# Will this change to a Trainium2 kernel pass its check?

The kernel runs 3 model parts in a row (sana, mpt1b, qwenmoe) on the 8 cores of one Trainium2 chip. It is written with Tile and Bass and kept as a source tree under src/, which a build step joins into one file. The check builds it, runs it in the instruction-level simulator with the race detector on, and compares the outputs with a reference. The source before the change passes.

## The change

~~~diff
--- a/src/mpt1b/loads.py
+++ b/src/mpt1b/loads.py
@@ -6,10 +6,10 @@
     return w.rearrange("(t p) n -> p t n", p=P)
 def pairs_of(w):
     return w.rearrange("(c p j) n -> p c (j n)", c=8, j=2)
-def attention(kit):
+def attention(kit, after):
     live, ins = kit.live, kit.ins
     live["wqkv_m"] = w = kit.mem.place("wqkv_m", [P, 3, cfg.STEPS, cfg.OWN], BF16)
-    kit.stream.load(w, [(w[:, j].rearrange("p (c j) n -> p c (j n)", j=2), pairs_of(ins[f"mpt1b_w_{x}"])) for j, x in enumerate("qkv")])
+    kit.stream.load(w, [(w[:, j].rearrange("p (c j) n -> p c (j n)", j=2), pairs_of(ins[f"mpt1b_w_{x}"])) for j, x in enumerate("qkv")], after=after)
 def projection(kit, after):
     kit.live["wo_m"] = wo = kit.mem.place("wo_m", [P, cfg.STEPS, cfg.OWN], BF16)
     kit.stream.load(wo, [(wo[:], steps_of(kit.ins["mpt1b_w_o"]))], after=after)
--- a/src/mpt1b/mlp.py
+++ b/src/mpt1b/mlp.py
@@ -29,20 +29,23 @@
         live["hidT_m"][i] = kit.mem.place("hidT_m", [P, cfg.HIDDEN // P, P], BF16)
     out = transpose.blocks(kit, [hid[:, 512 * half + t:512 * (half + 1):4] for t in range(4)], "tr2")
     evac.copy(kit, live["hidT_m"][i][:, half * 4:half * 4 + 4, :], out[:], "dve")
-def down(kit, i):
+def down(kit, i, chunks):
     live, mem = kit.live, kit.mem
-    part = mem.place("part_m", [P, cfg.WIDTH], BF16)
-    for c in range(4):
+    if chunks[0] == 0:
+        live["part_m"][i] = mem.place("part_m", [P, cfg.WIDTH], BF16)
+    part = live["part_m"][i]
+    for c in chunks:
         bank = mem.bank("mm", [P, 512])
         at = slice(c * 512, (c + 1) * 512)
         matmul.add_up(kit.nc, bank[:], [(live["hidT_m"][i][:, s, :], live["wdn_m"][s][:, at]) for s in range(8)])
         evac.copy(kit, part[:, at], bank[:], "act" if c % 2 else "dve")
-    kit.exchange.send((live["recv_m"][i][:], part[:], "R p (S f) -> S p R f", None), form="rearrange")
+    if chunks[-1] == 3:
+        kit.exchange.send((live["recv_m"][i][:], part[:], "R p (S f) -> S p R f", None), form="rearrange")
 def finish(kit, i):
     live, mem, nc = kit.live, kit.mem, kit.nc
     bank = mem.bank("one", [P, cfg.OWN])
     matmul.add_up(nc, bank[:], [(live["ident"][:], live["recv_m"][i][:, c, :]) for c in range(8)])
-    mine = mem.place("y0", [P, cfg.OWN], BF16)
+    mine = mem.place("y1", [P, cfg.OWN], BF16)
     nc.vector.tensor_tensor(mine[:], bank[:], live["x1_m"][i][:], op=ALU.add)
     spread = lambda ap: ap.rearrange("p (c n) -> p c n", c=8)
     moves = [(spread(live["y1"][i * P:(i + 1) * P]), mine[:], "R p f -> S p R f", None)]
--- a/src/mpt1b/order.py
+++ b/src/mpt1b/order.py
@@ -2,7 +2,7 @@
 from src.common.kit import ACT, BF16, F32, P
 from src.mpt1b import attention as att, config as cfg, mlp
 HALF = range(0, 8), range(8, 16)
-def attention(kit, next_load):
+def attention(kit, next_load, fill):
     live, mem = kit.live, kit.mem
     live["mix_m"] = mix = mem.place("mixall_m", [P, cfg.TILES, cfg.STEPS, P], BF16)
     live["h2_m"] = h2 = mem.place("h2all_m", [P, cfg.TILES, cfg.STEPS, P], BF16)
@@ -21,6 +21,7 @@
         att.qkv(kit, 2, HALF[0])
         att.scores(kit, 1)
         att.qkv(kit, 2, HALF[1])
+        next_load(kit)
         att.turn_qk(kit, 2)
         att.values(kit, 1)
         att.scores(kit, 2)
@@ -31,47 +32,52 @@
         mlp.statistics(kit, 0)
         mlp.project(kit, 2)
         mlp.normalize(kit, 0)
-        next_load(kit, live["turned"])
+        fill(kit, range(0, 3))
         mlp.statistics(kit, 1)
         mlp.normalize(kit, 1)
+        fill(kit, range(3, 6))
         mlp.statistics(kit, 2)
         mlp.normalize(kit, 2)
-def products(kit, shared, send, later, fill):
+        fill(kit, range(6, 8))
+def products(kit, shared, send, store, later):
     live, mem = kit.live, kit.mem
-    live |= {"hid_m": {}, "hidT_m": {}}
+    live |= {"hid_m": {}, "hidT_m": {}, "part_m": {}}
     live["recv_m"] = {i: mem.place("recv_m", [P, 8, cfg.OWN], BF16) for i in range(cfg.TILES)}
     live["y1"] = kit.nc.dram_tensor("y1_all", [cfg.TILES * P, cfg.WIDTH], BF16)
+    rows_in, qkv, output, scores, values, project, finish = later
     with kit.exchange.block("out", [*(x[:] for x in live["recv_m"].values()), live["y1"][:, :], *shared], 11):
         mlp.up(kit, 0, 0)
         mlp.up(kit, 0, 1)
         mlp.turn(kit, 0, 0)
         mlp.up(kit, 1, 0)
         mlp.turn(kit, 0, 1)
-        fill(kit, range(0, 4))
-        mlp.down(kit, 0)
-        fill(kit, range(4, 8))
+        mlp.down(kit, 0, range(4))
         mlp.up(kit, 1, 1)
         mlp.turn(kit, 1, 0)
+        mlp.finish(kit, 0)
+        mlp.turn(kit, 1, 1)
+        mlp.down(kit, 1, range(4))
         send(kit, 0)
-        mlp.finish(kit, 0)
-        send(kit, 1)
+        rows_in(kit)
         mlp.up(kit, 2, 0)
-        mlp.turn(kit, 1, 1)
-        later[0](kit)
-        mlp.down(kit, 1)
-        later[1](kit)
+        qkv(kit)
         mlp.up(kit, 2, 1)
         mlp.turn(kit, 2, 0)
+        mlp.finish(kit, 1)
+        send(kit, 1)
+        output(kit)
+        mlp.turn(kit, 2, 1)
+        mlp.down(kit, 2, range(0, 2))
+        scores(kit)
+        mlp.down(kit, 2, range(2, 4))
         send(kit, 2)
-        mlp.finish(kit, 1)
-        send(kit, 3)
-        later[2](kit)
-        mlp.turn(kit, 2, 1)
-        mlp.down(kit, 2)
-        later[3](kit)
+        values(kit)
+        project(kit)
         mlp.store(kit, 0)
         mlp.store(kit, 1)
         mlp.finish(kit, 2)
+        send(kit, 3)
+        store(kit)
         mlp.store(kit, 2)
-        later[4](kit)
+        finish(kit)
 
--- a/src/mpt1b/plan.py
+++ b/src/mpt1b/plan.py
@@ -4,7 +4,7 @@
     "kT_m": ("outer", 10112, 1536, 1), "v_m": ("outer", 11648, 1536, 1), "qk_m": ("outer", 13184, 1024, 2),
     "qT_m": ("outer", 15232, 512, 2), "mixed_m": ("outer", 16256, 512, 2),
     "s_m": ("outer", 20224, 1536, 2), "soft_e": ("outer", 23296, 768, 2), "soft_p": ("outer", 24832, 768, 2), "pT_m": ("outer", 26368, 768, 2),
-    "gap": ("outer", 27904, 1536, 1),
+    "gap": ("outer", 27904, 1536, 1), "y1": ("outer", 28416, 512, 3),
     "hT_m": ("early", 18432, 12288, 1), "mixall_m": ("acts", 0, 12288, 1), "h2all_m": ("acts", 12288, 12288, 1), "alibi": ("acts", 55296, 3072, 1),
     "hid_m": ("acts", 24576, 2048, 2), "hidT_m": ("acts", 28672, 2048, 3), "part_m": ("acts", 0, 4096, 2), "recv_m": ("proj", 16384, 4096, 3),
 }
--- a/src/qwenmoe/attention.py
+++ b/src/qwenmoe/attention.py
@@ -45,26 +45,29 @@
         nc.vector.tensor_tensor(b[:], second, sin, op=ALU.mult)
         nc.vector.tensor_tensor(out[:, :, at], a[:], b[:], op=op)
     return out
-def attend(kit):
+def scores(kit):
     live, mem, nc = kit.live, kit.mem, kit.nc
     n = cfg.PAIRS
-    s = mem.bank("mm", [P, cfg.PAST + 1])[:n]
+    s = mem.bank("one", [P, cfg.PAST + 1])[:n]
     matmul.add_up(nc, s, [(live["diag_q"][:, j, :], live["kT_q"][:, j, :]) for j in range(n)])
-    p, new = softmax.rows(kit, s, n, ("qe_q", "qp_q"), cfg.SCALE, keep=cfg.PAST)
+    live["p_q"] = softmax.rows(kit, s, n, ("qe_q", "qp_q"), cfg.SCALE, keep=cfg.PAST)
+def values(kit):
+    live, mem, nc = kit.live, kit.mem, kit.nc
+    n, (p, new) = cfg.PAIRS, live["p_q"]
     bank = transpose.blocks(kit, [p[:, t * P:(t + 1) * P] for t in (0, 1)], "tr2")
     pT = mem.place("pT_q", [P, 2, n], BF16)
     evac.copy(kit, pT[:], bank[:, :, 0:n], "act")
     own = mem.place("own_q", [n, n], BF16)
     nc.vector.tensor_scalar(own[:], live["ident"][0:n, 0:n], new, None, op0=ALU.mult)
-    spread = mem.bank("mm", [P, n])
-    nc.tensor.matmul(spread[:], lhsT=live["ones"][0:n, :], rhs=own[:], start=True, stop=True)
-    mix = mem.bank("mm", [P, n])
+    both = mem.bank("one", [P, 2, n])
+    spread, mix = both[:, 0, :], both[:, 1, :]
+    nc.tensor.matmul(spread, lhsT=live["ones"][0:n, :], rhs=own[:], start=True, stop=True)
     for j in range(n):
         matmul.add_up(nc, mix[:, j:j + 1], [(live["v_q"][j][:, t, :], pT[:, t, j:j + 1]) for t in (0, 1)])
     part = mem.place("new_q", [P, n], F32)
-    nc.vector.tensor_tensor(part[:], live["vT_q"][:], spread[:], op=ALU.mult)
+    nc.vector.tensor_tensor(part[:], live["vT_q"][:], spread, op=ALU.mult)
     live["mixT_q"] = mixT = mem.place("mixT_q", [P, n], BF16)
-    nc.vector.tensor_tensor(mixT[:], mix[:], part[:], op=ALU.add)
+    nc.vector.tensor_tensor(mixT[:], mix, part[:], op=ALU.add)
 def project(kit):
     live, mem, nc = kit.live, kit.mem, kit.nc
     b = cfg.SEQS
@@ -74,13 +77,15 @@
         at = slice(c * 512, (c + 1) * 512)
         matmul.add_up(nc, bank[:b], [(live["mixT_q"][:, h * b:(h + 1) * b], live["wo_q"][:, h, at]) for h in (0, 1)])
         evac.copy(kit, part[:, at], bank[:b], "act" if c % 2 else "dve")
-    parts = live["parts_q"]
-    kit.exchange.send((parts[:], part, "R p f -> S (R p) f", None))
+    kit.exchange.send((live["parts_q"][:], part, "R p f -> S (R p) f", None))
+def finish(kit):
+    live, mem, nc = kit.live, kit.mem, kit.nc
+    b = cfg.SEQS
     out = mem.place("y2_q", [b, cfg.WIDTH], BF16)
     for c in range(4):
         bank = mem.bank("mm", [P, 512])
         at = slice(c * 512, (c + 1) * 512)
-        matmul.add_up(nc, bank[:b], [(live["ident"][0:cfg.ROWS, 1:cfg.ROWS:2], live["x_q"][:, at]), (live["pick"][:], parts[:, at])])
+        matmul.add_up(nc, bank[:b], [(live["ident"][0:cfg.ROWS, 1:cfg.ROWS:2], live["x_q"][:, at]), (live["pick"][:], live["parts_q"][:, at])])
         evac.copy(kit, out[:, at], bank[:b], "act" if c % 2 else "dve")
     nc.sync.dma_start(out=kit.outs[2][:, :], in_=out[:])
 def begin(kit):
--- a/src/sana/mlp.py
+++ b/src/sana/mlp.py
@@ -14,7 +14,7 @@
     spans = [slice(64, P) if s == 14 else slice(0, P) for s in range(cfg.STEPS)]
     matmul.add_up(kit.nc, bank[:], [(live["mix_all"][at, i, s, :], live["wo"][at, s, :]) for s, at in enumerate(spans)])
     live["x1"][i] = x1 = mem.place("x1", [P, cfg.OWN], F32)
-    kit.nc.vector.tensor_tensor(x1[:], bank[:], live["xb"][:, i, :], op=ALU.add)
+    live["projected"] = kit.nc.vector.tensor_tensor(x1[:], bank[:], live["xb"][:, i, :], op=ALU.add)
     rows.send_stats(kit, x1[:], live["stat"][i][:])
 def add_ones(kit, every):
     kit.nc.gpsimd.memset(every[ONES:ONES + 1, :, 16, :], 1.0)
--- a/src/sana/order.py
+++ b/src/sana/order.py
@@ -1,7 +1,7 @@
 from src.common import consts, evac
 from src.common.kit import ACT, BF16, F32, P
 from src.sana import config as cfg, heads, ln_in, loads, mlp
-def first_half(kit, next_load):
+def first_half(kit):
     loads.begin(kit)
     loads.row_load(kit, 0, kit.nc.scalar)
     consts.identity(kit)
@@ -33,7 +33,6 @@
             own_columns = loads.own_columns(kit, ("g_m", "b_m"))
             loads.row_share(kit, "wup", "sana_w_mup", "sana_b_mup")
             loads.row_share(kit, "wdn", "sana_w_mdown", "sana_b_mdown")
-            next_load(kit)
         if i > 0:
             heads.keys_values_out(kit, i - 1)
         heads.keys_values(kit, i)
@@ -46,7 +45,7 @@
     live["stat"] = {i: mem.place("stat_all", [P, 8, 6], F32) for i in cfg.ORDER}
     mlp.add_ones(kit, live["h2_all"])
     return [live["mix_all"][:], live["h2_all"][:], *(x[:] for x in live["stat"].values())]
-def mixes(kit, columns):
+def mixes(kit, columns, next_load):
     a, b, c, d = cfg.ORDER
     heads.keys_values_out(kit, cfg.TILES - 1)
     with kit.exchange.block("mix", buffers(kit), 12):
@@ -58,7 +57,7 @@
             (heads.mix, a), (heads.turn_queries, b), (heads.queries, c), (heads.send_mix, a),
             (heads.mix, b), (heads.turn_queries, c), (heads.queries, d), (heads.send_mix, b),
             (heads.mix, c), (heads.turn_queries, d), (heads.send_mix, c), (heads.mix, d), (heads.send_mix, d),
-            (mlp.residual, columns), (mlp.project, a), (mlp.project, b), (mlp.statistics, a), (mlp.project, c), (mlp.normalize, a), (mlp.statistics, b),
+            (mlp.residual, columns), (mlp.project, a), (next_load, "projected"), (mlp.project, b), (mlp.statistics, a), (mlp.project, c), (mlp.normalize, a), (mlp.statistics, b),
             (mlp.project, d), (mlp.normalize, b), (mlp.up, a), (mlp.statistics, c), (mlp.normalize, c),
             (mlp.up, b), (mlp.statistics, d), (mlp.normalize, d),
         ):
--- a/src/schedule.py
+++ b/src/schedule.py
@@ -9,23 +9,22 @@
     with kit.tc.manual_schedule(engines=ENGINES):
         stages(kit)
 def stages(kit):
-    columns = [sana.first_half(kit, mpt_loads.attention)]
+    columns = [sana.first_half(kit)]
     columns += consts.columns(kit, mpt_loads.columns(kit.ins) + qwen_loads.columns(kit.ins)), mpt_loads.slopes(kit)
-    sana.mixes(kit, columns)
+    sana.mixes(kit, columns, lambda kit, name: mpt_loads.attention(kit, kit.live[name]))
     sana.products(kit, mpt_attention.begin(kit), (mpt_attention.statistics, mpt_attention.normalize))
     mpt_loads.projection(kit, kit.live["turned"])
     mpt_loads.mlp_up(kit)
-    mpt.attention(kit, mpt_loads.mlp_down)
+    mpt.attention(kit, lambda kit: qwen_loads.cached(kit, "k"), qwen_loads.turn_keys)
+    mpt_loads.mlp_down(kit, kit.live["turned"])
     shared = qwen.begin(kit)
     kit.live["y0"] = y0 = kit.nc.dram_tensor("y0_all", [sana_config.ROWS, sana_config.WIDTH], BF16)
-    qwen_loads.cached(kit, "k")
     qwen_loads.projections(kit)
-    mpt.products(kit, [*shared, y0[:, :]], send_y0, [qwen.ln_in, qwen.qkv, first_output, qwen.attend, qwen.project], qwen_loads.turn_keys)
+    qwen_loads.cached(kit, "v")
+    mpt.products(kit, [*shared, y0[:, :]], send_y0, store_y0, (qwen.ln_in, qwen.qkv, qwen_loads.output, qwen.scores, qwen.values, qwen.project, qwen.finish))
 def send_y0(kit, i):
     sana_mlp.send_y0(kit, i)
-def first_output(kit):
-    qwen_loads.cached(kit, "v")
-    qwen_loads.output(kit)
+def store_y0(kit):
     for i in range(sana_config.TILES):
         sana_mlp.store(kit, i)
 
~~~

## Review

The change adds a plan entry "y1", moves some loads earlier and others later, and reorders sends. Which files make up src/, so that the memory, exchange and stream code can be opened?

~~~text
$ wc -l src/*
    1 src/NAME
  206 src/build.py
   61 src/common/arena.py
   44 src/common/consts.py
   19 src/common/evac.py
   20 src/common/exchange.py
   21 src/common/kit.py
    4 src/common/matmul.py
   19 src/common/norm.py
   27 src/common/rows.py
   17 src/common/softmax.py
   30 src/common/stream.py
    7 src/common/transpose.py
   19 src/main.py
   70 src/mpt1b/attention.py
   10 src/mpt1b/config.py
   34 src/mpt1b/loads.py
   54 src/mpt1b/mlp.py
   76 src/mpt1b/order.py
   10 src/mpt1b/plan.py
   92 src/qwenmoe/attention.py
    9 src/qwenmoe/config.py
   35 src/qwenmoe/loads.py
    9 src/qwenmoe/plan.py
   11 src/sana/config.py
   67 src/sana/heads.py
   23 src/sana/ln_in.py
   83 src/sana/loads.py
   57 src/sana/mlp.py
   79 src/sana/order.py
    9 src/sana/plan.py
   30 src/schedule.py
 1253 total
~~~

The listing names 32 files, with src/common/arena.py the likely home of memory placement. How does arena.py place a named tile, and what does it do about overlap between names?

~~~text
$ cat -n src/common/arena.py | sed -n '1,61p'
1	from concourse import mybir
2	BYTES = {mybir.dt.float32: 4, mybir.dt.bfloat16: 2, mybir.dt.int32: 4}
3	TOTAL = 212858
4	SIZES = (
5	    ("const", 2048),
6	    ("small", 2048),
7	    ("outer", 30336),
8	    ("proj", 32896),
9	    ("up", 32768),
10	    ("early", 32768),
11	    ("acts", 58368),
12	    ("rows", 8128),
13	    ("turn", 12736),
14	)
15	COMMON = {
16	    "ident": ("const", 0, 256, 1), "mask": ("const", 256, 256, 1), "ones": ("const", 512, 256, 1), "rows": ("const", 768, 256, 1),
17	    "block_cols": ("const", 1024, 160, 1), "cols": ("const", 1184, 160, 1), "cols_raw": ("small", 1600, 96, 1), "spare": ("const", 1408, 4, 1), "power": ("const", 1376, 4, 1),
18	    "stats": ("small", 1696, 128, 2), "mv": ("small", 256, 32, 4), "rstd": ("small", 384, 32, 4), "spread": ("small", 512, 32, 4),
19	    "stat_own": ("small", 640, 32, 4), "stat_all": ("rows", 6784, 192, 7),
20	    "soft_top": ("small", 1344, 32, 2), "soft_sum": ("small", 1408, 32, 2), "soft_inv": ("small", 1472, 32, 2), "soft_kept": ("small", 1536, 32, 2),
21	    "x1": ("rows", 0, 1120, 4), "y0": ("rows", 4480, 576, 4),
22	    "turned": ("turn", 0, 768, 3), "normal": ("turn", 2304, 576, 3),
23	}
24	BANK = 2048
25	BANKS = {
26	    "k": (0, 2), "v": (2, 2), "q": (0, 2), "nd": (2, 2),
27	    "mm": (0, 4), "tr": (4, 4),
28	    "ab": (0, 2), "c": (2, 1), "pv": (3, 1), "s": (4, 2), "tr2": (6, 2),
29	    "one": (4, 2), "keys": (6, 2),
30	}
31	class Arena:
32	    def __init__(self, ctx, tc, *plans):
33	        first, at = {}, 0
34	        for name, size in SIZES:
35	            first[name], at = at, at + size
36	        assert at <= TOTAL, at
37	        limit = dict(SIZES)
38	        self.spans = {}
39	        for plan in (COMMON, *plans):
40	            for name, (region, offset, size, slots) in plan.items():
41	                assert name not in self.spans and offset + (-(-size // 32) * 32) * slots <= limit[region], name
42	                self.spans[name] = (first[region] + offset, size, slots)
43	        self.pool = ctx.enter_context(tc.sbuf_pool(name="arena", bufs=1))
44	        self.psum = ctx.enter_context(tc.psum_pool(name="banks", bufs=1))
45	    def place(self, name, shape, dtype):
46	        at, size, slots = self.spans[name]
47	        need = BYTES[dtype]
48	        for n in shape[1:]:
49	            need *= n
50	        assert need <= size, (name, need, size)
51	        return self.pool.tile(list(shape), dtype, name=name, tag=name, offset=at, bufs=slots)
52	    def bank(self, kind, shape, dtype=mybir.dt.float32):
53	        first, slots = BANKS[kind]
54	        whole = self.psum.tile([128, BANK // BYTES[dtype]], dtype, name=kind, tag=kind, offset=first * BANK, bufs=slots)
55	        return shaped(whole, shape)
56	def shaped(whole, shape):
57	    n = 1
58	    for x in shape[1:]:
59	        n *= x
60	    part = whole[:shape[0], 0:n]
61	    return part if len(shape) == 2 else part.rearrange("p (a b) -> p a b", b=shape[2])
~~~

Lines 45 to 56 of arena.py place each name at a fixed offset with a slot count, with no assert there on overlaps between names; the outer region has 30336 bytes. What does the mpt1b plan hold around outer bytes 28416 to 29952 in the source?

~~~text
$ cat -n src/mpt1b/plan.py | sed -n '1,10p'
1	SPANS = {
2	    "wqkv_m": ("proj", 0, 24576, 1), "wo_m": ("proj", 24576, 8192, 1), "wdn_m": ("early", 0, 8192, 4), "wup_m": ("up", 0, 8192, 4),
3	    "slope": ("const", 1440, 8, 1), "slope_raw": ("const", 1472, 4, 1),
4	    "kT_m": ("outer", 10112, 1536, 1), "v_m": ("outer", 11648, 1536, 1), "qk_m": ("outer", 13184, 1024, 2),
5	    "qT_m": ("outer", 15232, 512, 2), "mixed_m": ("outer", 16256, 512, 2),
6	    "s_m": ("outer", 20224, 1536, 2), "soft_e": ("outer", 23296, 768, 2), "soft_p": ("outer", 24832, 768, 2), "pT_m": ("outer", 26368, 768, 2),
7	    "gap": ("outer", 27904, 1536, 1),
8	    "hT_m": ("early", 18432, 12288, 1), "mixall_m": ("acts", 0, 12288, 1), "h2all_m": ("acts", 12288, 12288, 1), "alibi": ("acts", 55296, 3072, 1),
9	    "hid_m": ("acts", 24576, 2048, 2), "hidT_m": ("acts", 28672, 2048, 3), "part_m": ("acts", 0, 4096, 2), "recv_m": ("proj", 16384, 4096, 3),
10	}
~~~

arena.py showed that regions are shared by every plan. Which qwenmoe tiles lie in which regions and offsets?

~~~text
$ cat -n src/qwenmoe/plan.py | sed -n '1,9p'
1	SPANS = {
2	    "wqkv_q": ("outer", 0, 24576, 1), "diag_q": ("outer", 24576, 2048, 1), "brow_q": ("outer", 26624, 1536, 1), "turn_q": ("outer", 28160, 256, 1),
3	    "v_q": ("proj", 0, 8192, 2), "kT_q": ("acts", 36864, 16448, 1), "k_q": ("proj", 0, 8192, 2), "wo_q": ("up", 0, 8192, 1),
4	    "parts_q": ("proj", 28672, 4096, 1), "x_q": ("acts", 8192, 4096, 1), "pick": ("const", 1504, 32, 1),
5	    "h_q": ("turn", 0, 4096, 1), "y2_q": ("turn", 4096, 4096, 1), "hT_q": ("turn", 8192, 512, 1), "vrow_q": ("turn", 8704, 512, 1),
6	    "turned_q": ("turn", 9216, 1024, 1), "turn_a": ("turn", 10240, 1024, 1), "turn_b": ("turn", 11264, 1024, 1),
7	    "vT_q": ("turn", 12288, 128, 1), "pT_q": ("turn", 12416, 128, 1), "own_q": ("turn", 12544, 64, 1), "new_q": ("turn", 12608, 128, 1),
8	    "mixT_q": ("const", 1600, 64, 1), "qe_q": ("turn", 8192, 514, 1), "qp_q": ("turn", 8736, 514, 1), "part_q": ("turn", 0, 4096, 1),
9	}
~~~

The plans show k_q and v_q at proj 0 to 16384, wqkv_m at proj 0 to 24576, recv_m at proj 16384 to 28672, and turn_q ending at outer 28416, where the new y1 begins. Which tiles and engines do up, turn, down, finish and store of mpt1b use in the source?

~~~text
$ cat -n src/mpt1b/mlp.py | sed -n '1,54p'
1	from src.common import evac, matmul, norm, rows, transpose
2	from src.common.kit import ACT, ALU, BF16, F32, P
3	from src.mpt1b import config as cfg
4	def project(kit, i):
5	    live, mem = kit.live, kit.mem
6	    bank = mem.bank("one", [P, cfg.OWN])
7	    matmul.add_up(kit.nc, bank[:], [(live["mix_m"][:, i, s, :], live["wo_m"][:, s, :]) for s in range(cfg.STEPS)])
8	    live["x1_m"][i] = x1 = mem.place("x1", [P, cfg.OWN], F32)
9	    kit.nc.vector.tensor_tensor(x1[:], bank[:], live["y0_own"][i + cfg.FIRST][:, 0:cfg.OWN], op=ALU.add)
10	    rows.send_stats(kit, x1[:], live["stat_m"][i][:])
11	def statistics(kit, i):
12	    kit.live["ln2_m"][i] = norm.finish(kit, kit.live["stat_m"][i][:], cfg.EPS)
13	def normalize(kit, i):
14	    live = kit.live
15	    h = rows.normalized(kit, live["x1_m"][i][:], live["ln2_m"][i])
16	    rows.turn_and_send(kit, h[:], live["h2_m"][:, i], "tr2", live["g_m_m"], pairs=True)
17	def up(kit, i, half):
18	    live = kit.live
19	    at = slice(half * 512, (half + 1) * 512)
20	    if half == 0:
21	        live["hid_m"][i] = kit.mem.place("hid_m", [P, cfg.HIDDEN], BF16)
22	    bank = kit.mem.bank("mm", [P, 512])
23	    matmul.add_up(kit.nc, bank[:], [(live["h2_m"][:, i, s, :], live["wup_m"][s][:, at]) for s in range(cfg.STEPS)])
24	    return kit.nc.scalar.activation(live["hid_m"][i][:, at], bank[:], ACT.Gelu_apprx_tanh)
25	def turn(kit, i, half):
26	    live = kit.live
27	    hid = live["hid_m"][i]
28	    if half == 0:
29	        live["hidT_m"][i] = kit.mem.place("hidT_m", [P, cfg.HIDDEN // P, P], BF16)
30	    out = transpose.blocks(kit, [hid[:, 512 * half + t:512 * (half + 1):4] for t in range(4)], "tr2")
31	    evac.copy(kit, live["hidT_m"][i][:, half * 4:half * 4 + 4, :], out[:], "dve")
32	def down(kit, i):
33	    live, mem = kit.live, kit.mem
34	    part = mem.place("part_m", [P, cfg.WIDTH], BF16)
35	    for c in range(4):
36	        bank = mem.bank("mm", [P, 512])
37	        at = slice(c * 512, (c + 1) * 512)
38	        matmul.add_up(kit.nc, bank[:], [(live["hidT_m"][i][:, s, :], live["wdn_m"][s][:, at]) for s in range(8)])
39	        evac.copy(kit, part[:, at], bank[:], "act" if c % 2 else "dve")
40	    kit.exchange.send((live["recv_m"][i][:], part[:], "R p (S f) -> S p R f", None), form="rearrange")
41	def finish(kit, i):
42	    live, mem, nc = kit.live, kit.mem, kit.nc
43	    bank = mem.bank("one", [P, cfg.OWN])
44	    matmul.add_up(nc, bank[:], [(live["ident"][:], live["recv_m"][i][:, c, :]) for c in range(8)])
45	    mine = mem.place("y0", [P, cfg.OWN], BF16)
46	    nc.vector.tensor_tensor(mine[:], bank[:], live["x1_m"][i][:], op=ALU.add)
47	    spread = lambda ap: ap.rearrange("p (c n) -> p c n", c=8)
48	    moves = [(spread(live["y1"][i * P:(i + 1) * P]), mine[:], "R p f -> S p R f", None)]
49	    if i == 0:
50	        moves.insert(0, (spread(live["x_q"][:]), mine[0:live["x_q"].shape[0], :], "R p f -> S p R f", None))
51	    kit.exchange.send(*moves)
52	def store(kit, i):
53	    at = slice(i * P, (i + 1) * P)
54	    kit.nc.sync.dma_start(out=kit.outs[1][at, :], in_=kit.live["y1"][at, :])
~~~

Lines 32 to 54 of mpt1b/mlp.py show part_m, recv_m and the "y0" tile in finish. The later steps of qwenmoe are interleaved with these. Which tiles and banks do the qwenmoe steps read and write, and where do they send?

~~~text
$ cat -n src/qwenmoe/attention.py | sed -n '1,80p'
1	from src.common import evac, matmul, norm, softmax, transpose
2	from src.common.kit import ALU, BF16, F32, P
3	from src.qwenmoe import config as cfg
4	def ln_in(kit):
5	    live, mem, nc = kit.live, kit.mem, kit.nc
6	    x = live["x_q"][:]
7	    stat = norm.stats(kit, x, cfg.STAT_CHUNKS, mem.place("stats", [P, 5, 6], F32)[0:cfg.ROWS, 0:cfg.STAT_CHUNKS, :])
8	    _, rstd = norm.finish(kit, stat, cfg.EPS, rms=True)
9	    h = mem.place("h_q", [P, cfg.WIDTH], BF16)[0:cfg.ROWS, :]
10	    nc.vector.tensor_scalar(h, x, rstd, None, op0=ALU.mult)
11	    live["hT_q"] = hT = mem.place("hT_q", [P, cfg.STEPS, cfg.SEQS], BF16)
12	    for first in (0, 8):
13	        bank = transpose.blocks(kit, [h[:, s::cfg.STEPS] for s in range(first, first + 8)], "tr2")
14	        gain = live["g_a_q"][:, first:first + 8].unsqueeze(2).to_broadcast([P, 8, cfg.SEQS])
15	        nc.vector.tensor_tensor(hT[:, first:first + 8, :], bank[:, :, 1:cfg.ROWS:2], gain, op=ALU.mult)
16	def qkv(kit):
17	    live, mem, nc = kit.live, kit.mem, kit.nc
18	    n, b = cfg.OWN, cfg.SEQS
19	    hT, w, bias, one = live["hT_q"], live["wqkv_q"], live["brow_q"], live["ones"][0:1, 0:b]
20	    qk, v = mem.bank("mm", [P, 2 * n])[:b], mem.bank("mm", [P, n])[:b]
21	    for s in range(cfg.STEPS):
22	        nc.tensor.matmul(qk, lhsT=hT[:, s, :], rhs=w[:, 0:2, s, :], start=s == 0, stop=False)
23	        nc.tensor.matmul(v, lhsT=hT[:, s, :], rhs=w[:, 2, s, :], start=s == 0, stop=False)
24	    nc.tensor.matmul(qk, lhsT=one, rhs=bias[:, 0:2 * n], start=False, stop=True)
25	    nc.tensor.matmul(v, lhsT=one, rhs=bias[:, 2 * n:], start=False, stop=True)
26	    turned = turn(kit, qk.rearrange("p (g e) -> p g e", e=P))
27	    v_row = mem.place("vrow_q", [cfg.SEQS, n], BF16)
28	    evac.copy(kit, v_row[:], v, "act")
29	    blocks = [turned[:, g, :] for g in range(4)] + [v_row[:, h * P:(h + 1) * P] for h in (0, 1)]
30	    bank = transpose.blocks(kit, blocks, "tr2")
31	    pairs = lambda ap: ap.rearrange("p (h b) -> p h b", b=b)
32	    evac.copy(kit, pairs(live["diag_q"][:].rearrange("p a b -> p (a b)")[:, 0:cfg.PAIRS ** 2:cfg.PAIRS + 1]), bank[:, 0:2, 0:b], "dve")
33	    evac.copy(kit, pairs(live["kT_q"][:, :, cfg.PAST]), bank[:, 2:4, 0:b], "act")
34	    live["vT_q"] = vT = mem.place("vT_q", [P, cfg.PAIRS], F32)
35	    evac.copy(kit, pairs(vT[:]), bank[:, 4:6, 0:b], "act")
36	def turn(kit, v):
37	    live, mem, nc = kit.live, kit.mem, kit.nc
38	    shape = [cfg.SEQS, 4, 64]
39	    cos, sin = (live["turn_q"][:, j:j + 1, :].to_broadcast(shape) for j in (0, 1))
40	    lo, hi = v[:, :, 0:64], v[:, :, 64:P]
41	    out = mem.place("turned_q", [cfg.SEQS, 4, P], BF16)
42	    a, b = (mem.place(f"turn_{x}", shape, F32) for x in "ab")
43	    for first, second, op, at in ((lo, hi, ALU.subtract, slice(0, 64)), (hi, lo, ALU.add, slice(64, P))):
44	        nc.vector.tensor_tensor(a[:], first, cos, op=ALU.mult)
45	        nc.vector.tensor_tensor(b[:], second, sin, op=ALU.mult)
46	        nc.vector.tensor_tensor(out[:, :, at], a[:], b[:], op=op)
47	    return out
48	def attend(kit):
49	    live, mem, nc = kit.live, kit.mem, kit.nc
50	    n = cfg.PAIRS
51	    s = mem.bank("mm", [P, cfg.PAST + 1])[:n]
52	    matmul.add_up(nc, s, [(live["diag_q"][:, j, :], live["kT_q"][:, j, :]) for j in range(n)])
53	    p, new = softmax.rows(kit, s, n, ("qe_q", "qp_q"), cfg.SCALE, keep=cfg.PAST)
54	    bank = transpose.blocks(kit, [p[:, t * P:(t + 1) * P] for t in (0, 1)], "tr2")
55	    pT = mem.place("pT_q", [P, 2, n], BF16)
56	    evac.copy(kit, pT[:], bank[:, :, 0:n], "act")
57	    own = mem.place("own_q", [n, n], BF16)
58	    nc.vector.tensor_scalar(own[:], live["ident"][0:n, 0:n], new, None, op0=ALU.mult)
59	    spread = mem.bank("mm", [P, n])
60	    nc.tensor.matmul(spread[:], lhsT=live["ones"][0:n, :], rhs=own[:], start=True, stop=True)
61	    mix = mem.bank("mm", [P, n])
62	    for j in range(n):
63	        matmul.add_up(nc, mix[:, j:j + 1], [(live["v_q"][j][:, t, :], pT[:, t, j:j + 1]) for t in (0, 1)])
64	    part = mem.place("new_q", [P, n], F32)
65	    nc.vector.tensor_tensor(part[:], live["vT_q"][:], spread[:], op=ALU.mult)
66	    live["mixT_q"] = mixT = mem.place("mixT_q", [P, n], BF16)
67	    nc.vector.tensor_tensor(mixT[:], mix[:], part[:], op=ALU.add)
68	def project(kit):
69	    live, mem, nc = kit.live, kit.mem, kit.nc
70	    b = cfg.SEQS
71	    part = mem.place("part_q", [P, cfg.WIDTH], BF16)[:b, :]
72	    for c in range(4):
73	        bank = mem.bank("mm", [P, 512])
74	        at = slice(c * 512, (c + 1) * 512)
75	        matmul.add_up(nc, bank[:b], [(live["mixT_q"][:, h * b:(h + 1) * b], live["wo_q"][:, h, at]) for h in (0, 1)])
76	        evac.copy(kit, part[:, at], bank[:b], "act" if c % 2 else "dve")
77	    parts = live["parts_q"]
78	    kit.exchange.send((parts[:], part, "R p f -> S (R p) f", None))
79	    out = mem.place("y2_q", [b, cfg.WIDTH], BF16)
80	    for c in range(4):
~~~

Lines 33 and 52 of qwenmoe/attention.py show a write of kT_q and a read of it. How do cached, turn_keys, projections and output of qwenmoe load k_q, v_q, kT_q, diag_q, wqkv_q and wo_q, and what do their loads wait for?

~~~text
$ cat -n src/qwenmoe/loads.py | sed -n '1,35p'
1	from src.common import evac, transpose
2	from src.common.kit import BF16, P
3	from src.qwenmoe import config as cfg
4	def columns(ins):
5	    return [("g_a_q", ins["qwenmoe_g_a"], cfg.STEPS)]
6	def projections(kit):
7	    live, mem, ins = kit.live, kit.mem, kit.ins
8	    live["wqkv_q"] = w = mem.place("wqkv_q", [P, 3, cfg.STEPS, cfg.OWN], BF16)
9	    live["brow_q"] = b = mem.place("brow_q", [1, 3 * cfg.OWN], BF16)
10	    live["turn_q"] = t = mem.place("turn_q", [cfg.SEQS, 2, 64], BF16)
11	    n = cfg.OWN
12	    kit.stream.load(w, [(w[:, j], ins[f"qwenmoe_w_{x}"].rearrange("(p t) n -> p t n", p=P)) for j, x in enumerate("qkv")])
13	    kit.stream.load(b, [], [(b[:, j * n:(j + 1) * n], ins[f"qwenmoe_b_{x}"][None, :]) for j, x in enumerate("qkv")])
14	    kit.stream.load(t, [], [(t[:, j, :], ins[f"qwenmoe_{x}"][:, :].to_broadcast([cfg.SEQS, 64])) for j, x in enumerate(("cos", "sin"))])
15	    live["diag_q"] = d = mem.place("diag_q", [P, cfg.PAIRS, cfg.PAIRS], BF16)
16	    kit.nc.gpsimd.memset(d[:], 0.0)
17	def cached(kit, name):
18	    live, src = kit.live, kit.ins[f"qwenmoe_{name}_past"]
19	    live[f"{name}_q"] = {}
20	    for h in range(cfg.HEADS):
21	        tile = kit.mem.place(f"{name}_q", [P, cfg.SEQS, 2, P], BF16)
22	        kit.stream.load(tile, [(tile[:].rearrange("p b t e -> p b (t e)"), src[:, h].rearrange("b (p t) e -> p b (t e)", t=2))])
23	        live[f"{name}_q"] |= {h * cfg.SEQS + b: tile[:, b] for b in range(cfg.SEQS)}
24	def turn_keys(kit, groups):
25	    if groups[0] == 0:
26	        kit.live["kT_q"] = kit.mem.place("kT_q", [P, cfg.PAIRS, cfg.PAST + 1], BF16)
27	    keys, kT = kit.live["k_q"], kit.live["kT_q"]
28	    for g in groups:
29	        bank = transpose.blocks(kit, [keys[j][:, t, :] for j in range(4 * g, 4 * g + 4) for t in (0, 1)], "keys")
30	        evac.copy(kit, kT[:, 4 * g:4 * g + 4, 0:cfg.PAST].rearrange("p j (t s) -> p j t s", t=2),
31	                  bank[:].rearrange("p (j t) s -> p j t s", t=2), "act" if g % 2 else "dve")
32	def output(kit):
33	    live, mem = kit.live, kit.mem
34	    live["wo_q"] = wo = mem.place("wo_q", [P, cfg.HEADS, cfg.WIDTH], BF16)
35	    kit.stream.load(wo, [(wo[:], kit.ins["qwenmoe_w_o"].rearrange("(h p) n -> p h n", p=P))])
~~~

Lines 17 to 35 show k_q, v_q and wo_q loaded by kit.stream.load with no after argument, and kT_q placed when the first group is 0. Which engine or queue does the stream use, and what does after make it wait for?

~~~text
$ cat -n src/common/stream.py | sed -n '1,30p'
1	from concourse import mybir
2	RING, POOL_RING = 14, 6
3	SHORT = 1024
4	class Stream:
5	    def __init__(self, tc):
6	        self.tc, self.nc, self.turn, self.pool_turn = tc, tc.nc, 0, 0
7	        self.ring = [tc.alloc_semaphore(f"stream{i}") for i in range(RING)]
8	        self.pool_ring = [tc.alloc_semaphore(f"pool_stream{i}") for i in range(POOL_RING)]
9	    def load(self, tile, pairs, pool=(), queue=None, after=None, short=False):
10	        if short:
11	            pairs = [(dst[:, s], src[:, s]) for dst, src in pairs for s in range(dst.shape[1])]
12	        done = {}
13	        if pairs:
14	            sem = self.ring[self.turn % RING]
15	            self.turn += 1
16	            done[sem, 16 * len(pairs)] = [tile]
17	        if pool:
18	            pool_sem = self.pool_ring[self.pool_turn % POOL_RING]
19	            self.pool_turn += 1
20	            done[pool_sem, 16 * len(pool)] = [tile]
21	        with self.tc.tile_critical(name="load", done=done):
22	            if after is not None:
23	                info = mybir.DependencyInfo(mybir.DependencyClass.Sync, mybir.DependencyReason.DATA)
24	                self.tc.add_manual_dep(self.tc.active_crit_inst, after.ins.name, info, reason="load policy")
25	            for dst, src in pairs:
26	                more = {"max_dma_last_dim": SHORT} if short else {}
27	                (queue or self.nc.sync).dma_start(out=dst, in_=src, **more).then_inc(sem, 16)
28	            for dst, src in pool:
29	                with self.nc.allow_non_contiguous_dma("vectors of a few hundred values"):
30	                    self.nc.gpsimd.dma_start(out=dst, in_=src).then_inc(pool_sem, 16)
~~~

Lines 9 to 30 of stream.py show loads issued on nc.sync by default, and after turned into a manual dependency. Hazards to weigh: y1 against "gap" in outer, sync-queue blocking, the shared PSUM bank of spread and mix, the 11 send counts. For the bank now shared by spread and mix: what do the docs say on start, zero regions and bank collisions in PSUM?

~~~text
$ grep -rnE 'zero.?region|same (PSUM )?bank|accumulation group|bank (collision|conflict)|start=True|start flag' docs
(library or docs, not printed)
~~~

docs/trainium-docs/memories/02-psum.md lines 111 to 169 say a start clears the flag bits of its whole bank, on the partition quadrants its matmul writes, and that data which the matmul does not write stays as it was, and programming-models/02-tile.md line 303 says Tile serialises same-bank pairs of one tensor unless both are matmuls or PE transposes, so closed groups of spread and mix look safe. Which engines does the manual schedule hold in program order, sync among them?

~~~text
$ cat -n src/schedule.py | sed -n '1,30p'
1	from concourse import mybir
2	from src.common import consts
3	from src.common.kit import BF16
4	from src.mpt1b import attention as mpt_attention, loads as mpt_loads, order as mpt
5	from src.qwenmoe import attention as qwen, loads as qwen_loads
6	from src.sana import config as sana_config, mlp as sana_mlp, order as sana
7	ENGINES = {getattr(mybir.EngineType, x) for x in ("PE", "Activation", "DVE", "Pool", "SP")}
8	def run(kit):
9	    with kit.tc.manual_schedule(engines=ENGINES):
10	        stages(kit)
11	def stages(kit):
12	    columns = [sana.first_half(kit, mpt_loads.attention)]
13	    columns += consts.columns(kit, mpt_loads.columns(kit.ins) + qwen_loads.columns(kit.ins)), mpt_loads.slopes(kit)
14	    sana.mixes(kit, columns)
15	    sana.products(kit, mpt_attention.begin(kit), (mpt_attention.statistics, mpt_attention.normalize))
16	    mpt_loads.projection(kit, kit.live["turned"])
17	    mpt_loads.mlp_up(kit)
18	    mpt.attention(kit, mpt_loads.mlp_down)
19	    shared = qwen.begin(kit)
20	    kit.live["y0"] = y0 = kit.nc.dram_tensor("y0_all", [sana_config.ROWS, sana_config.WIDTH], BF16)
21	    qwen_loads.cached(kit, "k")
22	    qwen_loads.projections(kit)
23	    mpt.products(kit, [*shared, y0[:, :]], send_y0, [qwen.ln_in, qwen.qkv, first_output, qwen.attend, qwen.project], qwen_loads.turn_keys)
24	def send_y0(kit, i):
25	    sana_mlp.send_y0(kit, i)
26	def first_output(kit):
27	    qwen_loads.cached(kit, "v")
28	    qwen_loads.output(kit)
29	    for i in range(sana_config.TILES):
30	        sana_mlp.store(kit, i)
~~~

Line 7 of schedule.py lists PE, Activation, DVE, Pool and SP for the manual schedule, so each of these runs in traced order. Is wqkv_m read after qkv(2, HALF[1]), and who reads gap in mpt1b/attention.py?

~~~text
$ cat -n src/mpt1b/attention.py | sed -n '1,70p'
1	from src.common import evac, matmul, norm, rows, softmax, transpose
2	from src.common.kit import ALU, BF16, F32, P
3	from src.mpt1b import config as cfg
4	N = cfg.OWN
5	def biases(kit):
6	    nc, mem, live = kit.nc, kit.mem, kit.live
7	    n = cfg.TILES * P
8	    gap = mem.place("gap", [P, n], F32)
9	    nc.gpsimd.iota(gap[:], pattern=[[-1, n]], base=n - P, channel_multiplier=1, allow_small_or_imprecise_dtypes=True)
10	    live["alibi"] = alibi = mem.place("alibi", [P, cfg.HEADS, n], F32)
11	    for h in range(cfg.HEADS):
12	        nc.vector.tensor_scalar(alibi[:, h, :], gap[:], live["slope"][:, h:h + 1], None, op0=ALU.mult)
13	        nc.gpsimd.affine_select(out=alibi[:, h, :], in_=alibi[:, h, :], pattern=[[-1, n]], compare_op=ALU.is_ge,
14	                                fill=cfg.MASKED, base=n - P, channel_multiplier=1)
15	def begin(kit):
16	    live, mem = kit.live, kit.mem
17	    live["hT_m"] = hT = mem.place("hT_m", [P, cfg.TILES, cfg.STEPS, P], BF16)
18	    live["stat_y0"] = {i + cfg.FIRST: mem.place("stat_all", [P, 8, 6], F32) for i in range(cfg.TILES)}
19	    live["kT_m"] = mem.place("kT_m", [P, cfg.HEADS, cfg.TILES * P], BF16)
20	    live["v_m"] = mem.place("v_m", [P, cfg.TILES, N], BF16)
21	    live |= {"qk_m": {}, "qT_m": {}, "p_m": {}, "ab_m": {}, "ln1_m": {}}
22	    return [hT[:], *(x[:] for x in live["stat_y0"].values())]
23	def statistics(kit, row_tile):
24	    kit.live["ln1_m"][row_tile] = norm.finish(kit, kit.live["stat_y0"][row_tile][:], cfg.EPS)
25	def normalize(kit, row_tile):
26	    live = kit.live
27	    h = rows.normalized(kit, live["y0_own"][row_tile][:, 0:N], live["ln1_m"][row_tile])
28	    rows.turn_and_send(kit, h[:], live["hT_m"][:, row_tile - cfg.FIRST], "tr2", live["g_a_m"], pairs=True)
29	def qkv(kit, i, part=range(cfg.STEPS)):
30	    live, mem, nc = kit.live, kit.mem, kit.nc
31	    hT, w = live["hT_m"], live["wqkv_m"]
32	    if part[0] == 0:
33	        live["ab_m"][i] = mem.bank("ab", [P, 2 * N]), mem.bank("c", [P, N])
34	    ab, c = live["ab_m"][i]
35	    for s in part:
36	        edge = dict(start=s == 0, stop=s == cfg.STEPS - 1)
37	        nc.tensor.matmul(ab[:], lhsT=hT[:, i, s, :], rhs=w[:, 0:2, s, :], **edge)
38	        nc.tensor.matmul(c[:], lhsT=hT[:, i, s, :], rhs=w[:, 2, s, :], **edge)
39	    if part[-1] == cfg.STEPS - 1:
40	        live["qk_m"][i] = qk = mem.place("qk_m", [P, 2 * N], BF16)
41	        evac.copy(kit, qk[:], ab[:], "dve")
42	        evac.copy(kit, live["v_m"][:, i, :], c[:], "act")
43	def turn_qk(kit, i):
44	    live = kit.live
45	    bank = transpose.blocks(kit, [live["qk_m"][i][:, b * P:(b + 1) * P] for b in range(4)], "tr2")
46	    live["qT_m"][i] = qT = kit.mem.place("qT_m", [P, cfg.HEADS, P], BF16)
47	    evac.copy(kit, qT[:], bank[:, 0:2, :], "act")
48	    evac.copy(kit, live["kT_m"][:, :, i * P:(i + 1) * P], bank[:, 2:4, :], "dve")
49	def scores(kit, i):
50	    live, mem, nc = kit.live, kit.mem, kit.nc
51	    n, full = (i + 1) * P, cfg.TILES * P
52	    for h in range(cfg.HEADS):
53	        bank = mem.bank("s", [P, n])
54	        nc.tensor.matmul(bank[:], lhsT=live["qT_m"][i][:, h, :], rhs=live["kT_m"][:, h, 0:n], start=True, stop=True)
55	        s = mem.place("s_m", [P, full], F32)
56	        nc.vector.scalar_tensor_tensor(s[:, :n], bank[:], cfg.SCALE, live["alibi"][:, h, full - n:], op0=ALU.mult, op1=ALU.add)
57	        live["p_m"][i, h] = softmax.rows(kit, s[:, :n], P)
58	def values(kit, i):
59	    live, mem = kit.live, kit.mem
60	    mixed = mem.place("mixed_m", [P, cfg.HEADS, P], BF16)
61	    out = mem.bank("pv", [P, cfg.HEADS, P])
62	    for h in range(cfg.HEADS):
63	        p = live["p_m"][i, h]
64	        turned = transpose.blocks(kit, [p[:, b * P:(b + 1) * P] for b in range(i + 1)], "tr2")
65	        pT = mem.place("pT_m", [P, cfg.TILES, P], BF16)
66	        evac.copy(kit, pT[:, :i + 1, :], turned[:], "act" if h else "dve")
67	        matmul.add_up(kit.nc, out[:, h, :], [(live["v_m"][:, b, h * P:(h + 1) * P], pT[:, b, :]) for b in range(i + 1)])
68	    evac.copy(kit, mixed[:], out[:], "act")
69	    every = live["mix_m"][:, i].rearrange("p (c h) r -> p c h r", h=cfg.HEADS)
70	    kit.exchange.send((every, mixed[:], "R p h r -> S p R h r", None))
~~~

The last reads of wqkv_m are in qkv, lines 37 and 38, traced for tile 2 before the place where k_q is loaded; gap is read by DVE at line 12, in biases. One side remains: overlap of tags at fixed offsets. Where does the Tile page describe offset and overlap dependencies?

~~~text
$ grep -rnE 'tile_critical.*done|done=|offset=.*(overlap|alias)|overlap.*offset|overlapping tiles|manual_schedule' docs/trainium-docs/programming-models/02-tile.md
(library or docs, not printed)
~~~

The Tile page, 02-tile.md line 48, says a first write waits for the last use of earlier tiles on its bytes, so offset overlaps are tracked. No hazard found in the lines read fires.

## Verdict

1. The change delays wqkv_m, loads and turns k_q during attention, reorders sends, gives finish its own y1 tile, and splits down and attend.
2. SBUF: by 02-tile.md line 48, a first write to a tile waits until older tiles on the same bytes are done with. k_q follows the last wqkv_m matmuls (mpt1b/attention.py 37-38); kT_q ends at acts 36864+16448=53312, below alibi at 55296. v_q follows the key transposes.
3. y1 ends at outer 28416+3*512=29952, within 30336, and begins where turn_q ends (28160+256). Three tiles have three slots, so finish(0) needs no send_y0 first, as the shared y0 slots likely required.
4. Order: the five engines follow traced order. Each added wait (projected, turned, slot releases) points to earlier code, so SP closes no cycle. The entry barrier's code was not read; the buffers and send counts given to the blocks are unchanged.
5. Sends: 3 down, 3 finish, 4 y0, 1 project make 11. Stores follow their sends; ln_in follows finish(0).
6. The weightiest risk is spread and mix in one bank. Spread's group closes before mix; a start keeps the data that its matmul does not write, and Tile serialises same-bank pairs of one tensor unless both are matmuls or PE transposes (02-tile.md line 303). qkv already mixes one-row and full-height matmuls in one bank. Result: likely passes.

Forecast: passes.

## The check

~~~text
tile_stack_sana_mpt1b_qwenmoe.py: 30 modules, 1090 lines
Relative error of output 0 in the simulator: 2.831e-03
Relative error of output 1 in the simulator: 4.243e-03
Relative error of output 2 in the simulator: 5.215e-03
1 passed
~~~

## What the pass rests on

The check passed with relative errors of 2.831e-03, 4.243e-03 and 5.215e-03, so it agreed with the forecast. The order in the changed products puts mlp.finish(0) before the first send_y0, which the four "y0" slots of arena.py line 21 would not allow if sana's four tiles held them. Does the kernel still build when finish takes its tile from "y0" again?

The tile name "y1" in finish of src/mpt1b/mlp.py guards the new order. sana's down places four "y0" tiles, one per entry of ORDER, in four slots, and send_y0 reads each later. The changed products traces mlp.finish(0) before send(kit, 0). With "y0" in finish, a fifth tile needs a slot while the four are still to be sent, and Pool keeps the traced order, so send_y0(0) stays behind the send of finish(0). The build should stop in a deadlock on a tile slot of "y0".

~~~diff
--- a/src/mpt1b/mlp.py
+++ b/src/mpt1b/mlp.py
@@ -45,7 +45,7 @@
     live, mem, nc = kit.live, kit.mem, kit.nc
     bank = mem.bank("one", [P, cfg.OWN])
     matmul.add_up(nc, bank[:], [(live["ident"][:], live["recv_m"][i][:, c, :]) for c in range(8)])
-    mine = mem.place("y1", [P, cfg.OWN], BF16)
+    mine = mem.place("y0", [P, cfg.OWN], BF16)
     nc.vector.tensor_tensor(mine[:], bank[:], live["x1_m"][i][:], op=ALU.add)
     spread = lambda ap: ap.rearrange("p (c n) -> p c n", c=8)
     moves = [(spread(live["y1"][i * P:(i + 1) * P]), mine[:], "R p f -> S p R f", None)]
~~~

Likely a deadlock at the build: Tile's scheduler should report a wait for a tile slot of "y0" at the place in finish, src/mpt1b/mlp.py line 48, since send_y0 of sana's four tiles comes later on Pool.

~~~text
tile_stack_sana_mpt1b_qwenmoe.py: 30 modules, 1090 lines
E   concourse.bass_interp.DeadlockException: Deadlock detected!
E   Tile wo_q_2314 (needed by I-2746, InstRemoteWaitInc from src/common/stream.py:21) is waiting for a slot of tag 'wo_q' (without tag= or offset=, a tile's tag is its name) of pool 'arena' (bufs=1); live tiles on the bytes of that tag's free slots: wup_m_1365.
E   Tile y0_2104 (needed by I-2105, InstTensorTensor from src/mpt1b/mlp.py:49) is waiting for a slot of tag 'y0' (without tag= or offset=, a tile's tag is its name) of pool 'arena' (bufs=4); all of that tag's slots are held by y0_1235, y0_1260, y0_1291, y0_1332.
E   If the tiles on a line above must be live at the same time, raise bufs= for their tag or give some of them another tag.
E   If tiles on the same bytes must be live at the same time, give one of them other bytes, for example with offset= or a larger ring window.
Core 0 deadlocked waiting for tile slot wo_q_2314 (space=SB, bytes=1048576, tag=Some("wo_q_arena_95")) in I-2746
Core 0 deadlocked waiting for tile slot y0_2104 (space=SB, bytes=73728, tag=Some("y0_arena_95")) in I-2105
(cores stuck: [0]; every core's waits and its program are in check.log)
1 failed
~~~

## Why

In the changed `products` of src/mpt1b/order.py, `mlp.finish(0)` is traced before every `send_y0`, while sana's `y0` tiles are still to be sent, and src/common/arena.py gives `y0` four slots. The change lets `finish` take its tile from `y1`, with three slots for three tiles, and the check passed. With only that line put back to `y0`, Tile's scheduler reported a deadlock at the build: `y0_2104`, needed at src/mpt1b/mlp.py line 49, waited while four other `y0` tiles held every slot; `wo_q` was listed too, waiting on bytes of `wup_m`. The runs do not isolate the key loads, the shared PSUM bank or the other reorderings.

In these versions, the build held where `send_y0(0)` was traced before `finish(0)` or `finish` had slots of its own, and deadlocked where neither was so.

Read before the verdict: src/common/arena.py:1-61, src/mpt1b/plan.py:1-10, src/qwenmoe/plan.py:1-9, src/mpt1b/mlp.py:1-54, src/qwenmoe/attention.py:1-80, src/qwenmoe/loads.py:1-35, src/common/stream.py:1-30, src/schedule.py:1-30, src/mpt1b/attention.py:1-70.
